# Will this change to a Trainium2 kernel pass its check?

The kernel runs 3 model parts in a row (dcn, ernie, nllbd) on the 8 cores of one Trainium2 chip. It is written with Tile and Bass and kept as a source tree under src/, which a build step joins into one file. The check builds it, runs it in the instruction-level simulator with the race detector on, and compares the outputs with a reference. The source before the change passes.

## The change

~~~diff
--- a/src/common/kit.py
+++ b/src/common/kit.py
@@ -17,7 +17,7 @@
         self.model.bank_of = self.arena.bank_of
         self.flags: set[str] = set()
         self.chain = None
-        self.left: dict[str, float] = {}
+        self.ranks: dict[str, int] = {}
         self.stream, self.pipeline = Stream(self, loads), Pipeline(self)
         self.sb, self.ring = self.arena.sb, self.arena.ring
         self.exchanges: dict[str, float] = {}
@@ -35,7 +35,7 @@
         self.log.append((stage, self.model.now))
         self.stream.pump()
     def stage(self, name: str, groups):
-        self.chain.left = self.left.get(name, self.chain.left)
+        self.chain.rank = self.ranks.get(name, self.chain.rank)
         self.enter(name)
         yield from groups
         self.flags.add(name)
--- a/src/common/weave.py
+++ b/src/common/weave.py
@@ -9,9 +9,8 @@
         except StopIteration as end:
             return end.value
 class Chain:
-    def __init__(self, name: str, groups):
-        self.name, self.groups, self.done, self.group = name, groups, False, None
-        self.left = 0.0
+    def __init__(self, name: str, groups, rank: int):
+        self.name, self.groups, self.rank, self.done, self.group = name, groups, rank, False, None
     def trace(self) -> None:
         self.group = next(self.groups, None)
         self.done = self.group is None
@@ -28,13 +27,13 @@
     for chain in chains:
         trace(chain)
     while any(not c.done for c in chains):
-        waiting = sorted(((c.start(model, kit.flags), -c.left, i) for i, c in enumerate(chains) if not c.done))
-        start, left, i = waiting[0]
+        waiting = sorted(((c.start(model, kit.flags), -c.rank, i) for i, c in enumerate(chains) if not c.done))
+        start, rank, i = waiting[0]
         chain = chains[i]
         assert start < float("inf"), [(c.name, c.group) for c in chains]
         engine, *rest = chain.group
         if engine != AFTER:
-            rivals = [w for w in waiting if w[1] < left and chains[w[2]].group[0] != AFTER]
+            rivals = [w for w in waiting if w[1] < rank and chains[w[2]].group[0] != AFTER]
             for other_start, _, j in sorted(rivals, key=lambda w: w[1]):
                 patience = min(PATIENCE, rest[0]) if chains[j].group[0] == engine else SAME
                 if other_start < start + patience:
--- a/src/plan.py
+++ b/src/plan.py
@@ -6,21 +6,21 @@
 from src.nllbd import plan as nllbd
 LONG = [
     ("dcn.in", 0, 8), ("dcn.c0", 8, 13), ("dcn.d1", 12, 22), ("dcn.d2", 21, 36), ("dcn.c1", 25, 36),
-    ("dcn.d3", 35, 40), ("dcn.c2", 39, 52), ("ernie.norm", 51, 63), ("nllbd.mem", 60, 66), ("ernie.qkv.a", 63, 75),
-    ("ernie.attn.a", 72, 79), ("ernie.o.a", 76, 82), ("ernie.x1.a", 79, 94), ("ernie.up.a", 91, 117),
-    ("ernie.down.a", 114, 123), ("ernie.out.a", 120, 131), ("nllbd.in", 128, 150), ("nllbd.qkv", 147, 152),
-    ("nllbd.attn", 149, 156), ("nllbd.o", 153, 179), ("nllbd.cq", 176, 187), ("nllbd.cattn", 184, 192),
-    ("nllbd.co", 189, 202), ("nllbd.up", 199, 208), ("nllbd.down", 205, 211), ("nllbd.out", 208, 214),
-    ("end", 214, 214),
+    ("dcn.d3", 35, 40), ("dcn.c2", 39, 52), ("ernie.norm", 51, 63), ("nllbd.mem", 60, 66), ("ernie.qkv.a", 63, 79),
+    ("ernie.attn.a", 76, 87), ("ernie.o.a", 84, 92), ("ernie.x1.a", 89, 101), ("ernie.up.a", 98, 125),
+    ("ernie.down.a", 122, 131), ("ernie.out.a", 128, 138), ("nllbd.in", 135, 155), ("nllbd.qkv", 152, 157),
+    ("nllbd.attn", 154, 160), ("nllbd.o", 157, 169), ("nllbd.cq", 166, 174), ("nllbd.cattn", 171, 179),
+    ("nllbd.co", 176, 189), ("nllbd.up", 186, 194), ("nllbd.down", 191, 199), ("nllbd.out", 196, 217),
+    ("end", 204, 217),
 ]
 HEAVY = [
-    ("ernie.attn.e", 74, 88), ("ernie.attn.b", 85, 104), ("ernie.attn.c", 101, 123), ("ernie.x1.b", 120, 146),
-    ("ernie.x1.c", 143, 175), ("ernie.out.b", 172, 197), ("ernie.out.c", 194, 217), ("end.fill", 214, 214),
+    ("ernie.attn.e", 69, 84), ("ernie.attn.b", 81, 116), ("ernie.attn.c", 113, 131), ("ernie.x1.b", 128, 140),
+    ("ernie.x1.c", 137, 183), ("ernie.out.b", 180, 207), ("ernie.out.c", 204, 207), ("end.fill", 204, 217),
 ]
 LIGHT = [
-    ("nllbd.ckv", 83, 84), ("ernie.qkv.e", 63, 77), ("ernie.qkv.b", 74, 97), ("ernie.qkv.c", 94, 104),
-    ("ernie.o.b", 101, 119), ("ernie.o.c", 116, 146), ("ernie.up.b", 143, 169), ("ernie.down.b", 166, 175),
-    ("ernie.up.c", 172, 185), ("ernie.down.c", 182, 214),
+    ("nllbd.ckv", 81, 82), ("ernie.qkv.e", 63, 72), ("ernie.qkv.b", 69, 92), ("ernie.qkv.c", 89, 116),
+    ("ernie.o.b", 113, 131), ("ernie.o.c", 128, 140), ("ernie.up.b", 137, 174), ("ernie.down.b", 171, 183),
+    ("ernie.up.c", 180, 203), ("ernie.down.c", 200, 217),
 ]
 STAGES = [Stage(*s, chain) for chain, stages in enumerate((LONG, HEAVY, LIGHT)) for s in stages]
 FIRST, LAST = "dcn.in", "end"
--- a/src/schedule.py
+++ b/src/schedule.py
@@ -21,13 +21,10 @@
     "ernie.hT.all.a": 8.5, "ernie.osum.in.a": 6.0, "ernie.h2T.all.a": 6.0, "ernie.part.in.a": 5.0,
     "nllbd.in": 5.0, "nllbd.mix.own": 4.5, "nllbd.mix.cross": 4.5, "nllbd.part.in": 4.0,
 }
-LEFT = {
-    "ernie.norm": 200, "nllbd.mem": 90, "ernie.qkv.a": 100, "ernie.attn.a": 99, "ernie.o.a": 98, "ernie.x1.a": 78, "ernie.up.a": 70,
-    "ernie.out.a": 60, "nllbd.in": 56, "nllbd.qkv": 48, "nllbd.attn": 46, "nllbd.o": 38, "nllbd.cq": 33, "nllbd.cattn": 30,
-    "nllbd.co": 22, "nllbd.up": 18, "nllbd.down": 14, "nllbd.out": 7,
-    "ernie.attn.e": 95, "ernie.attn.b": 94, "ernie.attn.c": 85, "ernie.x1.b": 75, "ernie.x1.c": 60, "ernie.out.b": 20, "ernie.out.c": 14,
-    "nllbd.ckv": 40, "ernie.qkv.e": 96, "ernie.qkv.b": 97, "ernie.qkv.c": 90, "ernie.o.b": 84, "ernie.o.c": 72, "ernie.up.b": 54,
-    "ernie.down.b": 44, "ernie.up.c": 38, "ernie.down.c": 30,
+RANKS = {
+    **{f"ernie.{name}": 8 for name in ("attn.e", "attn.b", "attn.c", "x1.b", "x1.c", "out.b", "out.c")},
+    **{f"ernie.{name}": 6 for name in ("qkv.e", "qkv.b", "qkv.c", "o.b", "o.c")},
+    **{name: 3 for name in ("nllbd.ckv", "ernie.up.b", "ernie.down.b", "ernie.up.c", "ernie.down.c")},
 }
 def run(tc, ins, outs) -> None:
     with tc.sbuf_pool(name="sbuf", bufs=1) as sbuf, tc.psum_pool(name="psum", bufs=1) as psum, tc.manual_schedule():
@@ -38,13 +35,11 @@
         with exchange.opened(kit, landings) as kit.net:
             dcn(kit)
             kit.exchanges, kit.outputs = EXCHANGES, make_outputs(kit)
-            kit.left = LEFT
-            weave(kit, [Chain("long", long_chain(kit)), Chain("heavy", heavy_chain(kit)), Chain("light", light_chain(kit))])
+            kit.ranks = RANKS
+            weave(kit, [Chain("long", long_chain(kit), 5), Chain("heavy", heavy_chain(kit), 8), Chain("light", light_chain(kit), 6)])
             kit.enter("end.fill")
-            kit.outputs["out1.c"].send()
-            kit.outputs["out1.c"].own()
+            kit.outputs["out1.c"].finish(fence=True)
             nllbd_leave.finish(kit)
-            kit.outputs["out1.c"].finish(fence=True)
         kit.enter("end")
         print("LOG", kit.model.free[PE], [(n, round(t, 1)) for n, t in kit.log])
 def make_outputs(kit) -> dict:
@@ -155,6 +150,9 @@
     for name in ("out1.e", "out1.b"):
         kit.outputs[name].finish()
     yield from stage("ernie.out.c", ernie_leave.run(kit, low, C))
+    yield POOL, 0.1
+    kit.outputs["out1.c"].send()
+    kit.outputs["out1.c"].own()
 def light_chain(kit):
     ring, stage, landed = kit.ring(3, 3), kit.stage, kit.net.landed
     yield AFTER, "nllbd.mem"
~~~

## Review

The change edits src/schedule.py in three hunks. In which order does run set up the three chains?

~~~text
$ cat -n src/schedule.py | sed -n '1,80p'
1	from src import plan
2	from src.common import consts, exchange, outputs
3	from src.common.dims import D, SHARE
4	from src.common.kit import Kit
5	from src.common.mm import warm
6	from src.common.vectors import Vectors
7	from src.common.model import PE, POOL
8	from src.common.weave import AFTER, Chain, weave
9	from src.dcn import cross, deep, pairs, tail
10	from src.dcn import enter as dcn_enter
11	from src.ernie import attention, mlp, oproj, qkv, rope
12	from src.ernie import enter as ernie_enter
13	from src.ernie import leave as ernie_leave
14	from src.ernie.config import A, B, C, QUERIES
15	from src.nllbd import attend, memory, narrow, residual
16	from src.nllbd import enter as nllbd_enter
17	from src.nllbd import leave as nllbd_leave
18	from src.nllbd import mlp as nllbd_mlp
19	OUTPUTS = {"out0": (4, SHARE), "out1.a": (1, SHARE // 2), "out1.e": (1, SHARE // 2), "out1.b": (1, SHARE), "out1.c": (1, SHARE)}
20	EXCHANGES = {
21	    "ernie.hT.all.a": 8.5, "ernie.osum.in.a": 6.0, "ernie.h2T.all.a": 6.0, "ernie.part.in.a": 5.0,
22	    "nllbd.in": 5.0, "nllbd.mix.own": 4.5, "nllbd.mix.cross": 4.5, "nllbd.part.in": 4.0,
23	}
24	LEFT = {
25	    "ernie.norm": 200, "nllbd.mem": 90, "ernie.qkv.a": 100, "ernie.attn.a": 99, "ernie.o.a": 98, "ernie.x1.a": 78, "ernie.up.a": 70,
26	    "ernie.out.a": 60, "nllbd.in": 56, "nllbd.qkv": 48, "nllbd.attn": 46, "nllbd.o": 38, "nllbd.cq": 33, "nllbd.cattn": 30,
27	    "nllbd.co": 22, "nllbd.up": 18, "nllbd.down": 14, "nllbd.out": 7,
28	    "ernie.attn.e": 95, "ernie.attn.b": 94, "ernie.attn.c": 85, "ernie.x1.b": 75, "ernie.x1.c": 60, "ernie.out.b": 20, "ernie.out.c": 14,
29	    "nllbd.ckv": 40, "ernie.qkv.e": 96, "ernie.qkv.b": 97, "ernie.qkv.c": 90, "ernie.o.b": 84, "ernie.o.c": 72, "ernie.up.b": 54,
30	    "ernie.down.b": 44, "ernie.up.c": 38, "ernie.down.c": 30,
31	}
32	def run(tc, ins, outs) -> None:
33	    with tc.sbuf_pool(name="sbuf", bufs=1) as sbuf, tc.psum_pool(name="psum", bufs=1) as psum, tc.manual_schedule():
34	        kit = Kit(tc, ins, outs, sbuf, psum, plan.STAGES, plan.slots(), plan.loads())
35	        kit.vec = Vectors(kit, plan.GROUPS)
36	        landings = {name: kit.sb(name)[:] for name in plan.LANDINGS}
37	        landings |= {name: outputs.landing(kit, name, *sizes) for name, sizes in OUTPUTS.items()}
38	        with exchange.opened(kit, landings) as kit.net:
39	            dcn(kit)
40	            kit.exchanges, kit.outputs = EXCHANGES, make_outputs(kit)
41	            kit.left = LEFT
42	            weave(kit, [Chain("long", long_chain(kit)), Chain("heavy", heavy_chain(kit)), Chain("light", light_chain(kit))])
43	            kit.enter("end.fill")
44	            kit.outputs["out1.c"].send()
45	            kit.outputs["out1.c"].own()
46	            nllbd_leave.finish(kit)
47	            kit.outputs["out1.c"].finish(fence=True)
48	        kit.enter("end")
49	        print("LOG", kit.model.free[PE], [(n, round(t, 1)) for n, t in kit.log])
50	def make_outputs(kit) -> dict:
51	    y0, ya, yb, yc = (kit.sb(name) for name in ("dcn.y", "ernie.y.a", "ernie.y.b", "ernie.y.c"))
52	    half, out = SHARE // 2, lambda name, *args, **more: outputs.Output(kit, name, *args, **more)
53	    every = [
54	        out("out0", y0[:], 0, 0, blocks=4, pieces=4),
55	        out("out1.a", ya[:], 1, 0, part=(1, 2)),
56	        out("out1.e", yb[:half, :], 1, 0, part=(0, 2)),
57	        out("out1.b", yb[half:, :], 1, 1),
58	        out("out1.c", yc[:], 1, 2),
59	    ]
60	    return {o.name: o for o in every}
61	def dcn(kit) -> None:
62	    consts.make(kit)
63	    dcn_enter.load(kit)
64	    kit.enter("dcn.in")
65	    warm(kit, 38)
66	    turns = kit.ring(2, 4)
67	    dcn_enter.turned(kit, turns, 0)
68	    kit.enter("dcn.c0")
69	    tiles = cross.start(kit, kit.ring(0, 2))
70	    dcn_enter.turned(kit, turns, 1)
71	    dcn_enter.own_channels(kit)
72	    kit.vec.turn("dcn.cols", kit.ring(6, 1))
73	    cross.run(kit, 0, tiles)
74	    kit.enter("dcn.d1")
75	    deep.first(kit, kit.ring(2, 4))
76	    kit.enter("dcn.d2")
77	    sums = deep.start_second(kit, kit.ring(2, 2))
78	    kit.enter("dcn.c1")
79	    cross.run(kit, 1, pairs.banks(kit.ring(0, 2), 4))
80	    deep.second(kit, sums)
~~~

The change adds the send of out1.c near line 155 of src/schedule.py. What do the lines of the three chains up to line 160 wait for and send?

~~~text
$ cat -n src/schedule.py | sed -n '81,160p'
81	    kit.enter("dcn.d3")
82	    sums = deep.last(kit, kit.ring(4, 4))
83	    kit.enter("dcn.c2")
84	    tail.cross(kit, kit.ring(0, 4))
85	    tail.norm(kit)
86	    rope.double(kit)
87	    warm(kit, 22)
88	    kit.vec.turn("ernie.cols", kit.ring(3, 1))
89	    kit.model.reset()
90	    tail.finish(kit, sums)
91	def long_chain(kit):
92	    high, stage, landed = kit.ring(6, 2), kit.stage, kit.net.landed
93	    y0, y1a = kit.outputs["out0"], kit.outputs["out1.a"]
94	    kit.hooks = {
95	        "ernie.osum.in.a": [lambda: ernie_enter.gather(kit, 2)],
96	        "ernie.h2T.all.a": [lambda: y0.send(1)],
97	        "nllbd.in": [lambda: y0.send(1)],
98	        "nllbd.mix.own": [lambda: y0.send(2), lambda: y1a.send(1)],
99	    }
100	    yield from stage("ernie.norm", ernie_enter.run(kit, kit.ring(0, 4)))
101	    yield from rope.tables(kit, kit.ring(2, 2))
102	    yield PE, 0.2
103	    kit.vec.turn("nllbd.turned", kit.ring(7, 1))
104	    yield from stage("nllbd.mem", memory.turned(kit, kit.ring(0, 2)))
105	    yield from stage("ernie.qkv.a", qkv.run(kit, high, QUERIES["a"]))
106	    yield from stage("ernie.attn.a", attention.attend(kit, "a", (0,), high, high, high))
107	    yield from stage("ernie.o.a", oproj.run(kit, high, A))
108	    yield from stage("ernie.x1.a", oproj.norm(kit, high, A))
109	    yield PE, 0.2
110	    kit.vec.turn("nllbd.norms", high)
111	    yield from stage("ernie.up.a", mlp.up(kit, high, A))
112	    yield from stage("ernie.down.a", mlp.down(kit, high, A))
113	    y0.own()
114	    yield from stage("ernie.out.a", ernie_leave.run(kit, high, A))
115	    yield from stage("nllbd.in", nllbd_enter.send(kit))
116	    yield from nllbd_enter.begin(kit)
117	    yield from narrow.norm(kit, high, kit.sb("nllbd.in"), "a", parts=2)
118	    yield from stage("nllbd.qkv", narrow.qkv(kit, high))
119	    yield from stage("nllbd.attn", attend.own(kit, high))
120	    banks = yield from residual.begin(kit, high, "o")
121	    yield from stage("nllbd.o", residual.run(kit, banks, "o", kit.sb("nllbd.in")))
122	    yield from stage("nllbd.cq", narrow.norm(kit, high, kit.sb("nllbd.x"), "c"))
123	    yield from narrow.cross_q(kit, high)
124	    yield AFTER, "nllbd.ckv"
125	    yield from stage("nllbd.cattn", attend.cross(kit, high))
126	    banks = yield from residual.begin(kit, high, "co")
127	    yield from stage("nllbd.co", residual.run(kit, banks, "co", kit.sb("nllbd.x")))
128	    yield from stage("nllbd.up", narrow.norm(kit, high, kit.sb("nllbd.x"), "m"))
129	    yield from nllbd_mlp.up(kit, high)
130	    yield from stage("nllbd.down", nllbd_mlp.down(kit, high))
131	    y0.finish()
132	    y1a.own()
133	    y1a.finish()
134	    ps = yield from nllbd_leave.begin(kit, high)
135	    yield from stage("nllbd.out", nllbd_leave.run(kit, ps))
136	def heavy_chain(kit):
137	    low, stage, landed = kit.ring(0, 3), kit.stage, kit.net.landed
138	    rings = kit.ring(0, 2), kit.ring(2, 1), kit.ring(2, 1)
139	    yield AFTER, "ernie.qkv.e"
140	    yield from stage("ernie.attn.e", attention.attend(kit, "e", (1,), *rings))
141	    yield AFTER, "ernie.qkv.b"
142	    yield from stage("ernie.attn.b", attention.attend(kit, "b", (2, 3), *rings))
143	    yield AFTER, "ernie.qkv.c"
144	    yield from stage("ernie.attn.c", attention.attend(kit, "c", (4, 5), *rings))
145	    for c in (B, C):
146	        yield from landed(f"ernie.osum.in.{c.name}")
147	        yield from stage(f"ernie.x1.{c.name}", oproj.norm(kit, low, c))
148	    yield from landed("ernie.part.in.b")
149	    yield from stage("ernie.out.b", ernie_leave.run(kit, low, B))
150	    for name in ("out1.e", "out1.b"):
151	        yield POOL, 0.1
152	        kit.outputs[name].send()
153	        kit.outputs[name].own()
154	    yield from landed("ernie.part.in.c")
155	    for name in ("out1.e", "out1.b"):
156	        kit.outputs[name].finish()
157	    yield from stage("ernie.out.c", ernie_leave.run(kit, low, C))
158	def light_chain(kit):
159	    ring, stage, landed = kit.ring(3, 3), kit.stage, kit.net.landed
160	    yield AFTER, "nllbd.mem"
~~~

src/schedule.py lines 50 to 60 showed Output objects for out0 and the four parts of out1. What do send, own and finish in src/common/outputs.py issue?

~~~text
$ cat -n src/common/outputs.py | sed -n '1,31p'
1	from concourse import mybir
2	from src.common.dims import BF16, CORES, D, SHARE, WIDE_BLOCK
3	SP = mybir.EngineType.SP
4	def landing(kit, name: str, blocks: int, rows: int):
5	    return kit.nc.dram_tensor(name.replace(".", "_"), [blocks, CORES, rows, D], BF16)[:, :, :, :]
6	class Output:
7	    def __init__(self, kit, name: str, rows, index: int, first: int, blocks: int = 1, part: tuple = (0, 1), pieces: int = 1):
8	        self.kit, self.name, self.rows, self.blocks, self.pieces, self.sent = kit, name, rows, blocks, pieces, 0
9	        start, step = part
10	        self.count = SHARE // step
11	        whole = kit.outs[index][first * WIDE_BLOCK : (first + blocks) * WIDE_BLOCK, :]
12	        self.out = whole.rearrange("(s r q e) d -> s r q e d", s=blocks, r=CORES, e=step)[:, :, :, start, :]
13	    def send(self, count: int = 99) -> None:
14	        land, n = self.kit.net.landings[self.name], self.count // self.pieces
15	        for i in range(self.sent, min(self.sent + count, self.pieces)):
16	            q = slice(i * n, (i + 1) * n)
17	            rows = self.rows[q.start * self.blocks : q.stop * self.blocks, :]
18	            self.kit.net.to_first(self.name, lambda rank: land[:, rank, q, :].rearrange("s q d -> q s d"), rows)
19	            self.sent = i + 1
20	    def own(self) -> None:
21	        self.kit.nc.sync.dma_start(out=self.out[:, 0].rearrange("s q d -> q s d"), in_=self.rows)
22	    def finish(self, fence: bool = False) -> None:
23	        kit, land = self.kit, self.kit.net.landings[self.name]
24	        self.send()
25	        kit.net.end_first(self.name, self.pieces)
26	        if fence:
27	            kit.nc.gpsimd.memset(kit.sb("fence")[:], 0.0)
28	        for arm in kit.tc.SwitchCoreId([SP]):
29	            if arm.logical % CORES == 0:
30	                for s in range(self.blocks):
31	                    kit.nc.sync.dma_start(out=self.out[s, 1:], in_=land[s, 1:])
~~~

The change edits the sort key and the rivals filter in src/common/weave.py. What else in this file reads left or rank, and how does patience decide the order of groups?

~~~text
$ cat -n src/common/weave.py | sed -n '1,44p'
1	from src.common.model import is_ap
2	AFTER = "after"
3	PATIENCE = 0.3
4	SAME = 0.12
5	def straight(groups):
6	    while True:
7	        try:
8	            next(groups)
9	        except StopIteration as end:
10	            return end.value
11	class Chain:
12	    def __init__(self, name: str, groups):
13	        self.name, self.groups, self.done, self.group = name, groups, False, None
14	        self.left = 0.0
15	    def trace(self) -> None:
16	        self.group = next(self.groups, None)
17	        self.done = self.group is None
18	    def start(self, model, flags: set) -> float:
19	        engine, *rest = self.group
20	        if engine == AFTER:
21	            return 0.0 if rest[0] in flags else float("inf")
22	        return max([model.free[engine]] + [model.when_written(x) if is_ap(x) else x.when_free(model) for x in rest[1:]])
23	def weave(kit, chains: list[Chain]) -> None:
24	    model = kit.model
25	    def trace(chain: Chain) -> None:
26	        kit.chain = chain
27	        chain.trace()
28	    for chain in chains:
29	        trace(chain)
30	    while any(not c.done for c in chains):
31	        waiting = sorted(((c.start(model, kit.flags), -c.left, i) for i, c in enumerate(chains) if not c.done))
32	        start, left, i = waiting[0]
33	        chain = chains[i]
34	        assert start < float("inf"), [(c.name, c.group) for c in chains]
35	        engine, *rest = chain.group
36	        if engine != AFTER:
37	            rivals = [w for w in waiting if w[1] < left and chains[w[2]].group[0] != AFTER]
38	            for other_start, _, j in sorted(rivals, key=lambda w: w[1]):
39	                patience = min(PATIENCE, rest[0]) if chains[j].group[0] == engine else SAME
40	                if other_start < start + patience:
41	                    start, chain = other_start, chains[j]
42	                    break
43	            model.now = start
44	        trace(chain)
~~~

src/schedule.py line 14 imports QUERIES from src/ernie/config.py. Which blocks and keys do queries a and e hold?

~~~text
$ cat -n src/ernie/config.py | sed -n '1,47p'
1	from dataclasses import dataclass
2	from src.common.dims import CORES, P, SHARE
3	PARTS = 3
4	MINE = PARTS * SHARE
5	TOKENS = CORES * MINE
6	BLOCKS = TOKENS // P
7	HEADS = 2
8	DIM = 128
9	HIDDEN = 384
10	EPS = 1e-6
11	SCALE = 0.088388348
12	@dataclass(frozen=True)
13	class Chunk:
14	    name: str
15	    start: int
16	    share: int
17	    @property
18	    def mine(self) -> slice:
19	        return slice(self.start, self.start + self.share)
20	    @property
21	    def cols(self) -> slice:
22	        return slice(CORES * self.start, CORES * (self.start + self.share))
23	    @property
24	    def tokens(self) -> int:
25	        return CORES * self.share
26	A, B, C = Chunk("a", 0, 16), Chunk("b", 16, 48), Chunk("c", 64, 32)
27	CHUNKS = (A, B, C)
28	@dataclass(frozen=True)
29	class Queries:
30	    name: str
31	    part: int
32	    start: int
33	    share: int
34	    keys: bool
35	    @property
36	    def cols(self) -> slice:
37	        first = CORES * (SHARE * self.part + self.start)
38	        return slice(first, first + CORES * self.share)
39	QUERIES = {q.name: q for q in (Queries("a", 0, 0, 16, True), Queries("e", 0, 16, 16, False), Queries("b", 1, 0, 32, True), Queries("c", 2, 0, 32, True))}
40	def keys_of(block: int) -> int:
41	    return max(2, block + 1)
42	def home(block: int):
43	    if block < 2:
44	        return (A, B)[block], slice(0, CORES), slice(0, SHARE // 2)
45	    half = CORES // 2
46	    cores = slice(0, half) if block % 2 == 0 else slice(half, CORES)
47	    return (B, cores, slice(16, 48)) if block < 4 else (C, cores, slice(0, 32))
~~~

src/schedule.py line 139 makes the heavy chain wait for ernie.qkv.e but not for ernie.qkv.a, whose rank now lies at 5 below light at 6. Which columns of kT and v does src/ernie/qkv.py write per query?

~~~text
$ cat -n src/ernie/qkv.py | sed -n '1,43p'
1	from src.common.dims import ACT, BF16, CORES, F32, KD, P, SHARE
2	from src.common.mm import busy, in_units, turn
3	from src.common.model import DVE, PE, SCALAR, Emptied
4	from src.ernie import rope
5	from src.ernie.config import HEADS, SCALE
6	def run(kit, ring, q):
7	    nc, wq, v, every = kit.nc, kit.sb("ernie.wq"), kit.sb("ernie.v"), kit.sb(f"ernie.hT.all.{'abc'[q.part]}")
8	    qT, kT, wide = kit.sb("ernie.qT"), kit.sb("ernie.kT"), SHARE * CORES
9	    all_cols = slice(q.part * wide, (q.part + 1) * wide)
10	    def of_keys(k: int):
11	        tokens = every[:, :, k, :]
12	        return tokens.rearrange("p r (e u) -> p e r u", e=2) if q.part == 0 else tokens
13	    def project(weight, rhs, n: int):
14	        ps = ring.next((P, n), F32)
15	        yield from in_units(nc, ps, ps[:], [(weight[:, k, :], rhs(k)) for k in range(KD)], n)
16	        return ps
17	    of_queries = lambda k: every[:, :, k, q.start : q.start + q.share]
18	    heads = [(wq[:, :, m * P : (m + 1) * P], of_queries, q.cols, qT[:, m, q.cols], SCALE) for m in range(HEADS)]
19	    keys = [(kit.sb("ernie.wk")[:], of_keys, all_cols, kT[:, all_cols], 1.0)]
20	    finish = None
21	    for i, (weight, rhs, cols, out, scale) in enumerate(keys * q.keys + heads):
22	        n = cols.stop - cols.start
23	        ps = yield from project(weight, rhs, n)
24	        raw = kit.sb(f"ernie.raw.{q.name}", i)[:, :n]
25	        yield SCALAR, 0.35, ps[:]
26	        nc.scalar.activation(out=raw, in_=ps[:], func=ACT.Copy, scale=scale)
27	        if finish:
28	            yield from finish
29	        yield DVE, 0.4, raw
30	        finish = rope.turn_pairs(kit, ring, raw, out, cols, q.name, 2 * i)
31	    if q.keys:
32	        vT = kit.sb(f"ernie.vT.{q.name}")
33	        ps = yield from project(kit.sb("ernie.wv")[:], of_keys, wide)
34	        yield SCALAR, 0.38, ps[:]
35	        nc.scalar.copy(out=vT[:], in_=ps[:])
36	    yield from finish
37	    if q.keys:
38	        back = ring.next((P, 2, P), BF16)
39	        yield PE, busy(2, P), Emptied(back), vT[:]
40	        for j in range(2):
41	            turn(kit, back[:, j, :], vT[:, j * P : (j + 1) * P], P)
42	        yield DVE, 0.3, back[:]
43	        nc.vector.tensor_copy(out=v[:, 2 * q.part : 2 * q.part + 2, :], in_=back[:])
~~~

src/schedule.py lines 139 to 144 give the waits of the heavy chain on the qkv stages. Which parts of qT, kT, v and mix does src/ernie/attention.py read and write for block 1 in ernie.attn.e?

~~~text
$ cat -n src/ernie/attention.py | sed -n '1,62p'
1	from src.common.dims import BF16, F32, HALF, P, spans
2	from src.common.mm import busy, turn
3	from src.common.model import DVE, PE, SCALAR, Emptied
4	from src.common.softmax import divide, peak, powers
5	from src.ernie.config import HEADS, home, keys_of
6	ONE = slice(0, 1)
7	def scores(kit, ps, head: int, block: int) -> None:
8	    nc, width, masks, kT = kit.nc, keys_of(block) * P, kit.sb("masks"), kit.sb("ernie.kT")
9	    q = kit.sb("ernie.qT")[:, head, block * P : (block + 1) * P]
10	    mask = (masks[:, 0::2, :], masks[:, 1:3, :])[block] if block < 2 else masks[:, 0, :]
11	    masked = slice(width - (2 * P if block < 2 else P), width)
12	    nc.tensor.matmul(ps[:, masked], lhsT=kit.sb("ident")[:], rhs=mask, start=True, stop=False)
13	    nc.tensor.matmul(ps[:, masked], lhsT=q, rhs=kT[:, masked], start=False, stop=True)
14	    for a, n in spans(masked.start, HALF):
15	        nc.tensor.matmul(ps[:, a : a + n], lhsT=q, rhs=kT[:, a : a + n], start=True, stop=True)
16	def attend(kit, name: str, blocks, for_scores, for_turns, for_mix):
17	    nc, v = kit.nc, kit.sb("ernie.v")
18	    tile = lambda part, i: kit.sb(f"ernie.{part}.{name}", i)
19	    def begin(i: int, block: int, head: int):
20	        width = keys_of(block) * P
21	        ps = for_scores.next((P, 1, width), F32)
22	        yield PE, busy(1, width + P), Emptied(ps), kit.sb("ernie.qT")[:, head, block * P : (block + 1) * P], kit.sb("ernie.kT")[:, :width]
23	        scores(kit, ps[:, 0, :], head, block)
24	        probs, stats = tile("p", i)[:, :, :width], tile("sm", i)
25	        yield DVE, 0.07 + width / 960, ps[:]
26	        peak(kit, ps, stats, ONE)
27	        yield SCALAR, 0.3 + width / 1200, stats[:, 0, :]
28	        powers(kit, ps, probs, stats, 0)
29	        return i, block, head, probs
30	    def turned(i: int, block: int, head: int, probs):
31	        yield DVE, 0.5, tile("sm", i)[:, 1, :]
32	        divide(kit, probs, tile("sm", i), ONE)
33	        n = keys_of(block)
34	        back = for_turns.next((P, n, P), BF16)
35	        yield PE, busy(n, P), Emptied(back), probs
36	        for k in range(n):
37	            turn(kit, back[:, k, :], probs[:, 0, k * P : (k + 1) * P], P)
38	        on_dve = head == 1 and block < 2
39	        yield (DVE if on_dve else SCALAR), 0.1 + n * P / 1200, back[:]
40	        copy = nc.vector.tensor_copy if on_dve else nc.scalar.copy
41	        copy(out=tile("pT", block)[:, :n, head, :], in_=back[:])
42	    def mixed(block: int):
43	        pT, n = tile("pT", block), keys_of(block)
44	        chunk, cores, cols = home(block)
45	        ps = for_mix.next((P, HEADS, P), F32)
46	        yield PE, busy(n, 2 * P), Emptied(ps), pT[:, :n, :, :], v[:, :n, :]
47	        for k in range(n):
48	            nc.tensor.matmul(ps[:], lhsT=v[:, k, :], rhs=pT[:, k, :, :], start=k == 0, stop=k == n - 1)
49	        yield DVE, 0.42, ps[:]
50	        out = kit.sb(f"ernie.mix.{chunk.name}")[:, :, cores, cols]
51	        nc.vector.tensor_copy(out=out, in_=ps[:].rearrange("p h (s q) -> p h s q", s=cores.stop - cores.start))
52	    before, to_mix = None, None
53	    units = [(block, head) for block in blocks for head in range(HEADS)]
54	    for i, unit in enumerate([*units, None]):
55	        this = (yield from begin(i, *unit)) if unit else None
56	        if before:
57	            yield from turned(*before)
58	        if to_mix is not None:
59	            yield from mixed(to_mix)
60	        to_mix = before[1] if before and before[2] == HEADS - 1 else None
61	        before = this
62	    yield from mixed(to_mix)
~~~

src/ernie/attention.py lines 22 and 46 name, and lines 13 and 48 read, kT and v columns of blocks 0 and 1, which src/ernie/qkv.py takes as outputs in lines 19 and 43 for query a. Does when_written in src/common/model.py hold a group back while those columns are unwritten?

~~~text
$ cat -n src/common/model.py | sed -n '1,79p'
1	from concourse import bass
2	from src.common.dims import BANK, F32, size_of
3	PE, SCALAR, DVE, POOL = "PE", "SCALAR", "DVE", "POOL"
4	ENGINES = (PE, SCALAR, DVE, POOL)
5	SYNC = 0.05
6	FAST, SLOW = 1 / 1920, 1 / 1200
7	LEAST = 0.026
8	WINDOW, BAR = 3.413, 3072.0
9	def is_ap(x) -> bool:
10	    return isinstance(x, bass.AP)
11	def columns(ap) -> int:
12	    n = 1
13	    for size in ap.shape[1:]:
14	        n *= size
15	    return n
16	class Emptied:
17	    def __init__(self, tile):
18	        self.tile = tile[:]
19	    def when_free(self, model) -> float:
20	        return model.when_read(self.tile)
21	class Model:
22	    def __init__(self):
23	        self.bank_of: dict[str, int] = {}
24	        self.reset()
25	    def reset(self) -> None:
26	        self.free = dict.fromkeys(ENGINES, 0.0)
27	        self.written: dict[str, list] = {}
28	        self.read: dict[str, list] = {}
29	        self.matmuls = [(-WINDOW, 0.0, 2 * BAR)]
30	        self.now = 0.0
31	    def _where(self, ap) -> tuple[str, int, int]:
32	        name, size, (pitch, _), *dims = ap.tensor.name, size_of(ap.dtype), *ap.ap
33	        if isinstance(ap.offset, int):
34	            lo = ap.offset % pitch if pitch else ap.offset
35	            hi = lo + sum(step * (count - 1) for step, count in dims) + 1
36	        else:
37	            lo, hi = 0, pitch
38	        if name in self.bank_of:
39	            base = self.bank_of[name] * BANK
40	            return "psum", base + lo * size, base + hi * size
41	        return name, lo * size, hi * size
42	    @staticmethod
43	    def _last(table: dict, place, engine: str = "") -> float:
44	        key, lo, hi = place
45	        times = [t + (SYNC if who != engine else 0.0) for a, b, t, who in table.get(key, ()) if a < hi and lo < b]
46	        return max(times, default=0.0)
47	    def when_written(self, ap) -> float:
48	        return self._last(self.written, self._where(ap))
49	    def when_read(self, ap) -> float:
50	        return self._last(self.read, self._where(ap))
51	    def put(self, table: dict, place, time: float, engine: str) -> None:
52	        key, lo, hi = place
53	        rest = [x for x in table.get(key, ()) if not (lo <= x[0] and x[1] <= hi and x[2] <= time)]
54	        table[key] = [*rest, (lo, hi, time, engine)]
55	    def arrives(self, ap, time: float) -> None:
56	        self.put(self.written, self._where(ap), time, "")
57	    def run(self, engine: str, took: float, outs: list, ins: list, columns_: tuple = ()) -> None:
58	        ins, outs = [self._where(x) for x in ins], [self._where(x) for x in outs]
59	        start = self.free[engine]
60	        for place in ins:
61	            start = max(start, self._last(self.written, place, engine))
62	        for place in outs:
63	            start = max(start, self._last(self.written, place, engine), self._last(self.read, place, engine))
64	        if engine == PE:
65	            took = self._matmul(start, took, *columns_)
66	        end = self.free[engine] = start + took
67	        for place in ins:
68	            self.put(self.read, place, end, engine)
69	        for place in outs:
70	            self.put(self.written, place, end, engine)
71	    def work(self, until: float) -> float:
72	        since = until - WINDOW
73	        return sum(n * (min(end, until) - max(start, since)) / (end - start) for start, end, n in self.matmuls if end > since)
74	    def _matmul(self, start: float, passes: float, n: int, rows: int) -> float:
75	        self.matmuls = [m for m in self.matmuls if m[1] > start - WINDOW]
76	        took = passes * max(LEAST, n * (FAST if self.work(start) >= BAR else SLOW))
77	        self.matmuls.append((start, start + took, n * rows / 128))
78	        return took
79	def took(engine: str, name: str, kwargs: dict, out) -> float:
~~~

src/common/model.py lines 43 to 48 give 0.0 for unwritten columns, so a group of ernie.attn.e is not held back for kT or v. Which lines of lib/concourse deal with a read of unwritten memory?

~~~text
$ grep -rnE '(uninit|unwritten|never written|not been written|before (it is |being )?written|no writer|without (a )?writ|read before)' lib/concourse
(library or docs, not printed)
~~~

src/ernie/attention.py line 22 names, and line 13 reads, kT columns 0 to 255. What do the pages in docs/ say about a read of a tile that no earlier instruction wrote?

~~~text
$ grep -rnE '(uninit|unwritten|never written|not been written|NaN|read before|before .* writ|program order|trace order)' docs
(library or docs, not printed)
~~~

The greps pointed to lines 453 to 465 of bass_interp_rust.pyi, where the simulator's check raises by default on unwritten bytes or another tensor's, and to lines near 63 of 02-tile.md. How does Tile treat a tile that is read before its first write?

~~~text
$ cat -n docs/trainium-docs/programming-models/02-tile.md | sed -n '44,80p'
(library or docs, not printed)
~~~

src/common/model.py lines 43 to 48 leave unwritten columns at 0.0. Which lines of src/ name ernie.kT, ernie.v, or wait for ernie.qkv.a?

~~~text
$ grep -rnE 'ernie\.kT|ernie\.v"|ernie\.qT|ernie\.qkv\.a|AFTER, ' src
src/ernie/plan.py:76:        Slot("ernie.qT", (P, HEADS, TOKENS), BF16, "ernie.qkv.a", attn),
src/ernie/plan.py:77:        Slot("ernie.kT", (P, TOKENS), BF16, "ernie.qkv.a", attn),
src/ernie/plan.py:78:        Slot("ernie.v", (P, BLOCKS, P), BF16, "ernie.qkv.a", attn),
src/ernie/attention.py:8:    nc, width, masks, kT = kit.nc, keys_of(block) * P, kit.sb("masks"), kit.sb("ernie.kT")
src/ernie/attention.py:9:    q = kit.sb("ernie.qT")[:, head, block * P : (block + 1) * P]
src/ernie/attention.py:17:    nc, v = kit.nc, kit.sb("ernie.v")
src/ernie/attention.py:22:        yield PE, busy(1, width + P), Emptied(ps), kit.sb("ernie.qT")[:, head, block * P : (block + 1) * P], kit.sb("ernie.kT")[:, :width]
src/ernie/qkv.py:7:    nc, wq, v, every = kit.nc, kit.sb("ernie.wq"), kit.sb("ernie.v"), kit.sb(f"ernie.hT.all.{'abc'[q.part]}")
src/ernie/qkv.py:8:    qT, kT, wide = kit.sb("ernie.qT"), kit.sb("ernie.kT"), SHARE * CORES
src/nllbd/plan.py:8:    Group("nllbd.norms", {**{f"nllbd_{v}_{n}": D for n in "acm" for v in "gb"}, "nllbd_b_up": HIDDEN}, "ernie.qkv.a", "ernie.up.a", "nllbd.up"),
src/schedule.py:8:from src.common.weave import AFTER, Chain, weave
src/schedule.py:25:    "ernie.norm": 200, "nllbd.mem": 90, "ernie.qkv.a": 100, "ernie.attn.a": 99, "ernie.o.a": 98, "ernie.x1.a": 78, "ernie.up.a": 70,
src/schedule.py:105:    yield from stage("ernie.qkv.a", qkv.run(kit, high, QUERIES["a"]))
src/schedule.py:124:    yield AFTER, "nllbd.ckv"
src/schedule.py:139:    yield AFTER, "ernie.qkv.e"
src/schedule.py:141:    yield AFTER, "ernie.qkv.b"
src/schedule.py:143:    yield AFTER, "ernie.qkv.c"
src/schedule.py:160:    yield AFTER, "nllbd.mem"
src/schedule.py:168:        yield AFTER, f"ernie.attn.{c.name}"
src/common/exchange.py:53:            yield AFTER, f"{name}.sent"
src/plan.py:9:    ("dcn.d3", 35, 40), ("dcn.c2", 39, 52), ("ernie.norm", 51, 63), ("nllbd.mem", 60, 66), ("ernie.qkv.a", 63, 75),
~~~

The grep over src/ showed src/ernie/qkv.py as the file that takes ernie.kT and ernie.v to write, and no AFTER naming ernie.qkv.a. Other overlaps of the new plan stay open. Does the changed kernel stop on a read of unwritten SBUF?

## Verdict

1. LEFT put ernie.qkv.a at 100, above ernie.qkv.e at 96 and ernie.attn.e at 95. The change leaves the long chain at 5, below light at 6 and heavy at 8; src/common/weave.py lines 31 to 42 prefer the higher rank on equal starts, or when its start trails by less than the patience.
2. ernie.attn.e takes block 1. src/ernie/attention.py line 22 names, and line 13 reads, kT columns 0 to 255; line 48 reads v blocks 0 and 1. src/ernie/qkv.py takes these as outputs in lines 19 and 43 for query a; query e has keys False (config.py line 39).
3. src/schedule.py line 139 waits for ernie.qkv.e; the grep found no AFTER on ernie.qkv.a. src/common/model.py lines 45 to 46 return 0.0 for unwritten columns, so the group is not held back.
4. Both queries start after nllbd.mem on the same landing. Query e has two projections, query a four, and e wins ties. So attn.e likely reads kT, and at the latest v, before their writes. The new plan agrees: qkv.e 63 to 72, attn.e from 69, qkv.a until 79.
5. The later write likely waits for the read; by default the simulator's check raises on unwritten bytes or another tensor's.
6. Closed: out1.c is sent once (outputs.py lines 15 to 19), and its finish keeps a fence.
7. Open, weighed lower: SBUF overlaps under the new times, which could deadlock the build.

Forecast: bad read.

## The check

~~~text
tile_stack_dcn_ernie_nllbd.py: 43 modules, 1935 lines
E   concourse.bass_interp.WorkerFailure: Worker process crashed during simulation: 1 (exit code 1), 2 (exit code 1), 3 (exit code 1), 4 (exit code 1), 5 (exit code 1), 6 (exit code 1), 7 (exit code 1), 8 (exit code 1)
E   Worker 1 raised RuntimeError: Attempt to read data for sbuf tensor ernie_kT_0_4054 (id: 103) accessed memory that's potentially conflicting with
E     - dcn_cols_0_367 (debug: Some(OpDebugInfo(OpDebugInfoData { op_name: None, tensorizer_id: None, filename: Some("tile_stack_dcn_ernie_nllbd.py"), lineno: Some(111), bass_funcname: Some("common_arena__Arena.sb"), kernel_name: Some("test_tile_stack_dcn_ernie_nllbd:timed_kernel"), 
E    [len(self.mem_ids) = 233]
E   caused by RuntimeError: in instruction I-4106: OpDebugInfo(OpDebugInfoData { op_name: None, tensorizer_id: None, filename: Some("tile_stack_dcn_ernie_nllbd.py"), lineno: Some(228), bass_funcname: Some("common_model__Engine.__getattr__.<locals>.timed"), kernel_name: Some("test_tile_stack_dcn_ernie_nllbd:timed_kernel"), 
E   (The other workers' errors are in this exception's `raised`, and on stderr.)
1 failed
~~~

## Finding the cause

The run stopped at the read of ernie_kT over bytes of dcn_cols, as step 4 of the verdict had it, in instruction I-4106. Which stage times does the LOG line of this build give for the end of ernie.qkv.a and for ernie.attn.e?

~~~text
$ grep -rnE LOG check.log
(not printed)
~~~

The message names joined-file line 228, which is the engine wrapper of src/common/model.py, so that line does not show the calling stage. Do other workers or messages in check.log name another tensor, such as ernie_v?

~~~text
$ grep -rnE 'Attempt to read|conflicting|uninit|Deadlock|Race' check.log
34:RuntimeError: Attempt to read data for sbuf tensor ernie_kT_0_4054 (id: 103) accessed memory that's potentially conflicting with
54:RuntimeError: Attempt to read data for sbuf tensor ernie_kT_0_4054 (id: 103) accessed memory that's potentially conflicting with
74:RuntimeError: Attempt to read data for sbuf tensor ernie_kT_0_4054 (id: 103) accessed memory that's potentially conflicting with
94:RuntimeError: Attempt to read data for sbuf tensor ernie_kT_0_4054 (id: 103) accessed memory that's potentially conflicting with
114:RuntimeError: Attempt to read data for sbuf tensor ernie_kT_0_4054 (id: 103) accessed memory that's potentially conflicting with
134:RuntimeError: Attempt to read data for sbuf tensor ernie_kT_0_4054 (id: 103) accessed memory that's potentially conflicting with
154:RuntimeError: Attempt to read data for sbuf tensor ernie_kT_0_4054 (id: 103) accessed memory that's potentially conflicting with
174:RuntimeError: Attempt to read data for sbuf tensor ernie_kT_0_4054 (id: 103) accessed memory that's potentially conflicting with
191:E   Worker 1 raised RuntimeError: Attempt to read data for sbuf tensor ernie_kT_0_4054 (id: 103) accessed memory that's potentially conflicting with
~~~

All eight workers name ernie_kT, and the LOG line puts ernie.attn.e at 16.9 while ernie.attn.a, entered once ernie.qkv.a ends, comes at 23.6. Which times do the later stages have, against src/plan.py?

~~~text
$ cat -n check.log | sed -n '1,40p'
1	INFO:   [tile-sched] seeded slot tags at schedule_block entry: 229
2	INFO: coresim phase load the stock activation tables: 0.93s wall, 0.55s cpu in this process
3	INFO: coresim shared blob: 0.04GiB/core x 8 cores = 0.35GiB (poisoned at alloc) less 0.10GiB of inputs used in place; top mems: out_0=0.00GiB, out0=0.00GiB, nllbd_w_o=0.00GiB, nllbd_w_co=0.00GiB, dcn_x=0.00GiB, dcn_w_d2=0.00GiB, dcn_w_d1=0.00GiB, dcn_w_c2=0.00GiB; the run needs 0.3GiB (extra 0.0GiB), 0.3GiB fits
4	INFO: coresim phase allocate and poison shared mems (106 mems): 0.17s wall, 0.72s cpu in this process
5	INFO: forking 8 workers one after another
7	Worker: 1, cores: [0]
8	Worker: 2, cores: [1]
9	Worker: 3, cores: [2]
10	Worker: 4, cores: [3]
11	Worker: 5, cores: [4]
12	Worker: 6, cores: [5]
13	Worker: 7, cores: [6]
14	Worker: 8, cores: [7]
15	INFO: coresim phase fork 8 workers: 0.22s wall, 0.18s cpu in this process
16	INFO: coresim phase copy 0.1 GB of inputs into 8 cores (0.1 GB used in place): 0.06s wall, 0.07s cpu in this process
17	Worker 3 failed:
18	RuntimeError: in instruction I-4106: OpDebugInfo(OpDebugInfoData { op_name: None, tensorizer_id: None, filename: Some("tile_stack_dcn_ernie_nllbd.py"), lineno: Some(228), bass_funcname: Some("common_model__Engine.__getattr__.<locals>.timed"), kernel_name: Some("test_tile_stack_dcn_ernie_nllbd:timed_kernel"), ant_traceback: Some("  File \"test_sim_stack_dcn_ernie_nllbd.py\", line 1161, in test_tile_stack_dcn_ernie_nllbd\n    _rtest()\n  File \"test_sim_stack_dcn_ernie_nllbd.py\", line 867, in test_tile_stack_dcn_ernie_nllbd\n    _ret = tile_stack_dcn_ernie_nllbd_kernel(tc, ins, outs)\n  File \"src/main.py:20, in tile_stack_dcn_ernie_nllbd_kernel\n    schedule__run(tc, ins, outs)\n  File \"src/schedule.py:39, in schedule__run\n    common_weave__weave(kit, [common_weave__Chain(\"long\
34	RuntimeError: Attempt to read data for sbuf tensor ernie_kT_0_4054 (id: 103) accessed memory that's potentially conflicting with
37	Worker 7 failed:
38	RuntimeError: in instruction I-4106: OpDebugInfo(OpDebugInfoData { op_name: None, tensorizer_id: None, filename: Some("tile_stack_dcn_ernie_nllbd.py"), lineno: Some(228), bass_funcname: Some("common_model__Engine.__getattr__.<locals>.timed"), kernel_name: Some("test_tile_stack_dcn_ernie_nllbd:timed_kernel"), ant_traceback: Some("  File \"test_sim_stack_dcn_ernie_nllbd.py\", line 1161, in test_tile_stack_dcn_ernie_nllbd\n    _rtest()\n  File \"test_sim_stack_dcn_ernie_nllbd.py\", line 867, in test_tile_stack_dcn_ernie_nllbd\n    _ret = tile_stack_dcn_ernie_nllbd_kernel(tc, ins, outs)\n  File \"src/main.py:20, in tile_stack_dcn_ernie_nllbd_kernel\n    schedule__run(tc, ins, outs)\n  File \"src/schedule.py:39, in schedule__run\n    common_weave__weave(kit, [common_weave__Chain(\"long\
~~~

src/ now holds the changed kernel. How do RANKS and run read now, line for line?

~~~text
$ cat -n src/schedule.py | sed -n '20,46p'
20	EXCHANGES = {
21	    "ernie.hT.all.a": 8.5, "ernie.osum.in.a": 6.0, "ernie.h2T.all.a": 6.0, "ernie.part.in.a": 5.0,
22	    "nllbd.in": 5.0, "nllbd.mix.own": 4.5, "nllbd.mix.cross": 4.5, "nllbd.part.in": 4.0,
23	}
24	RANKS = {
25	    **{f"ernie.{name}": 8 for name in ("attn.e", "attn.b", "attn.c", "x1.b", "x1.c", "out.b", "out.c")},
26	    **{f"ernie.{name}": 6 for name in ("qkv.e", "qkv.b", "qkv.c", "o.b", "o.c")},
27	    **{name: 3 for name in ("nllbd.ckv", "ernie.up.b", "ernie.down.b", "ernie.up.c", "ernie.down.c")},
28	}
29	def run(tc, ins, outs) -> None:
30	    with tc.sbuf_pool(name="sbuf", bufs=1) as sbuf, tc.psum_pool(name="psum", bufs=1) as psum, tc.manual_schedule():
31	        kit = Kit(tc, ins, outs, sbuf, psum, plan.STAGES, plan.slots(), plan.loads())
32	        kit.vec = Vectors(kit, plan.GROUPS)
33	        landings = {name: kit.sb(name)[:] for name in plan.LANDINGS}
34	        landings |= {name: outputs.landing(kit, name, *sizes) for name, sizes in OUTPUTS.items()}
35	        with exchange.opened(kit, landings) as kit.net:
36	            dcn(kit)
37	            kit.exchanges, kit.outputs = EXCHANGES, make_outputs(kit)
38	            kit.ranks = RANKS
39	            weave(kit, [Chain("long", long_chain(kit), 5), Chain("heavy", heavy_chain(kit), 8), Chain("light", light_chain(kit), 6)])
40	            kit.enter("end.fill")
41	            kit.outputs["out1.c"].finish(fence=True)
42	            nllbd_leave.finish(kit)
43	        kit.enter("end")
44	        print("LOG", kit.model.free[PE], [(n, round(t, 1)) for n, t in kit.log])
45	def make_outputs(kit) -> dict:
46	    y0, ya, yb, yc = (kit.sb(name) for name in ("dcn.y", "ernie.y.a", "ernie.y.b", "ernie.y.c"))
~~~

The waits of heavy_chain lie past line 125 of the changed src/schedule.py. Which AFTER stands ahead of ernie.attn.e there?

~~~text
$ cat -n src/schedule.py | sed -n '128,171p'
128	    y1a.finish()
129	    ps = yield from nllbd_leave.begin(kit, high)
130	    yield from stage("nllbd.out", nllbd_leave.run(kit, ps))
131	def heavy_chain(kit):
132	    low, stage, landed = kit.ring(0, 3), kit.stage, kit.net.landed
133	    rings = kit.ring(0, 2), kit.ring(2, 1), kit.ring(2, 1)
134	    yield AFTER, "ernie.qkv.e"
135	    yield from stage("ernie.attn.e", attention.attend(kit, "e", (1,), *rings))
136	    yield AFTER, "ernie.qkv.b"
137	    yield from stage("ernie.attn.b", attention.attend(kit, "b", (2, 3), *rings))
138	    yield AFTER, "ernie.qkv.c"
139	    yield from stage("ernie.attn.c", attention.attend(kit, "c", (4, 5), *rings))
140	    for c in (B, C):
141	        yield from landed(f"ernie.osum.in.{c.name}")
142	        yield from stage(f"ernie.x1.{c.name}", oproj.norm(kit, low, c))
143	    yield from landed("ernie.part.in.b")
144	    yield from stage("ernie.out.b", ernie_leave.run(kit, low, B))
145	    for name in ("out1.e", "out1.b"):
146	        yield POOL, 0.1
147	        kit.outputs[name].send()
148	        kit.outputs[name].own()
149	    yield from landed("ernie.part.in.c")
150	    for name in ("out1.e", "out1.b"):
151	        kit.outputs[name].finish()
152	    yield from stage("ernie.out.c", ernie_leave.run(kit, low, C))
153	    yield POOL, 0.1
154	    kit.outputs["out1.c"].send()
155	    kit.outputs["out1.c"].own()
156	def light_chain(kit):
157	    ring, stage, landed = kit.ring(3, 3), kit.stage, kit.net.landed
158	    yield AFTER, "nllbd.mem"
159	    yield from stage("ernie.qkv.e", qkv.run(kit, ring, QUERIES["e"]))
160	    for name in "bc":
161	        yield from landed(f"ernie.hT.all.{name}")
162	        yield from stage(f"ernie.qkv.{name}", qkv.run(kit, ring, QUERIES[name]))
163	        if name == "b":
164	            yield from stage("nllbd.ckv", memory.products(kit, ring))
165	    for c in (B, C):
166	        yield AFTER, f"ernie.attn.{c.name}"
167	        yield from stage(f"ernie.o.{c.name}", oproj.run(kit, ring, c))
168	    for c in (B, C):
169	        yield from landed(f"ernie.h2T.all.{c.name}")
170	        yield from stage(f"ernie.up.{c.name}", mlp.up(kit, ring, c))
171	        yield from stage(f"ernie.down.{c.name}", mlp.down(kit, ring, c))
~~~

The LOG line answers that stage times in src/plan.py follow this build, with ernie.attn.e entered at 16.9 and ernie.attn.b at 28.7, and lines 134 to 135 wait for ernie.qkv.e and not for ernie.qkv.a. Does one more AFTER in heavy_chain restore the order of writes before reads?

The message names a read of ernie_kT over bytes last written through dcn_cols. The scores of ernie.attn.e (src/ernie/attention.py line 13) read kT columns 0 to 255, which ernie.qkv.a writes (src/ernie/qkv.py line 19). Line 134 of src/schedule.py waits for ernie.qkv.e; no wait names ernie.qkv.a. LEFT had put ernie.qkv.a at 100, above 96 and 95, which likely kept it first. With RANKS it runs at 5, set by the Chain("long", ..., 5) argument in line 39, below light at 6 and heavy at 8. The log enters ernie.attn.e at 16.9 and ernie.attn.a, after ernie.qkv.a, at 23.6. The model takes unwritten columns as ready at 0.0, so the scores were issued before the write of kT.

~~~diff
--- a/src/schedule.py
+++ b/src/schedule.py
@@ -131,6 +131,7 @@
 def heavy_chain(kit):
     low, stage, landed = kit.ring(0, 3), kit.stage, kit.net.landed
     rings = kit.ring(0, 2), kit.ring(2, 1), kit.ring(2, 1)
+    yield AFTER, "ernie.qkv.a"
     yield AFTER, "ernie.qkv.e"
     yield from stage("ernie.attn.e", attention.attend(kit, "e", (1,), *rings))
     yield AFTER, "ernie.qkv.b"
~~~

The kernel likely passes: ernie.attn.e should be entered once both ernie.qkv.a and ernie.qkv.e are done, near 23 in the log, and ernie.attn.b should come close to 29 as planned. The risk left is that shifted stages no longer fit the shared SBUF bytes of the plan.

~~~text
tile_stack_dcn_ernie_nllbd.py: 43 modules, 1936 lines
Relative error of output 0 in the simulator: 3.301e-03
Relative error of output 1 in the simulator: 4.540e-03
Relative error of output 2 in the simulator: 5.549e-03
1 passed
~~~

## Why

In src/schedule.py, heavy_chain waited for ernie.qkv.e before ernie.attn.e, but not for ernie.qkv.a, which writes the columns of ernie.kT and ernie.v that block 1 reads. LEFT gave ernie.qkv.a 100 and ernie.qkv.e 96; the ranks gave 5 and 6. The model returns 0.0 for unwritten columns, so it did not hold the scores back for ernie.kT. The failed run stopped at a read of ernie_kT over bytes of dcn_cols; adding AFTER "ernie.qkv.a" alone, with RANKS and the new plan kept, passed. The runs do not separate the ranks from the new plan times as trigger, nor test ernie.v by itself.

In these runs the wait for ernie.qkv.e did not secure the write of ernie.kT: with it and no AFTER naming ernie.qkv.a the source before the change passed and the changed one failed, and with an AFTER on ernie.qkv.a added the changed one passed.

Read before the verdict: src/schedule.py:1-80, src/schedule.py:81-160, src/common/outputs.py:1-31, src/common/weave.py:1-44, src/ernie/config.py:1-47, src/ernie/qkv.py:1-43, src/ernie/attention.py:1-62, src/common/model.py:1-79, docs/trainium-docs/programming-models/02-tile.md:44-80.
